# Will this change to a Trainium2 kernel pass its check?

The kernel runs 3 model parts in a row (beit, qwen317, starcoder3) on the 8 cores of one Trainium2 chip. It is written with Tile and Bass and kept as a source tree under src/, which a build step joins into one file. The check builds it, runs it in the instruction-level simulator with the race detector on, and compares the outputs with a reference. The source before the change passes.

## The change

~~~diff
--- a/src/qwen317/attention.py
+++ b/src/qwen317/attention.py
@@ -4,6 +4,7 @@
 from src.common.matmul import accumulate, flip
 from src.common.softmax import peak, weigh
 from src.common.stream import landed
+from src.common.warm import warm
 from src.qwen317.plan import part
 def score(k, at, m, turned):
     nc, s, t = k.nc, k.s, k.t
@@ -31,7 +32,7 @@
             last = nc.tensor.transpose(bank[:, i:i + 128], t.qp[:, 2 * m + e, r * 128:r * 128 + 128], t.ident[:])
     last.then_inc(s.pn, 1)
     by_act(k, t.qpts[:, m, :256 * b], bank[:, :256 * b], (s.pn, n + 1), s.fn[n % 4])
-    nc.tensor.wait_ge(s.fn[(n + 1) % 4], (n + 1) // 4)
+    warm(k, n + 1, 3)
     nc.tensor.wait_ge(s.fn[n % 4], n // 4 + 1)
     for e in range(2):
         for r in range(b):
--- a/src/schedule.py
+++ b/src/schedule.py
@@ -132,22 +132,25 @@
     at = q_qkv.product(k, at, 0, 8)
     at = q_qkv.rotate(k, at, 0)
     at = b_mlp.down(k, at, 1, 3, turned, 2)
-    n = at.n
-    at = q_qkv.turn(k, at, 0)
-    at = q_attn.score(k, at, 0, n)
-    at = q_qkv.product(k, at, 1, 8)
-    at = q_qkv.rotate(k, at, 1)
-    at = q_attn.mix(k, at, 0, u)
-    for eng in (nc.scalar, nc.vector):
-        for x in (5, 6):
-            eng.wait_ge(s.sent[x], 16)
-    at = q_attn.project(k, at, 0, at.n - 1, 10)
-    n = at.n
-    at = q_qkv.turn(k, at, 1)
-    at = q_attn.score(k, at, 1, n)
-    warm(k, at.n, 3)
-    at = q_attn.mix(k, at, 1, u + 2)
-    at = q_attn.project(k, at, 1, at.n - 1, 11)
+    warm(k, at.n, 4)
+    for m in range(2):
+        n = at.n
+        if m == 1:
+            at = q_qkv.product(k, at, 1, 8)
+            at = q_qkv.rotate(k, at, 1)
+            warm(k, at.n, 8)
+            n = at.n
+        at = q_qkv.turn(k, at, m)
+        warm(k, at.n, 3)
+        at = q_attn.score(k, at, m, n)
+        warm(k, at.n, 6)
+        at = q_attn.mix(k, at, m, u + 2 * m)
+        warm(k, at.n, 2)
+        if m == 0:
+            for eng in (nc.scalar, nc.vector):
+                for x in (5, 6):
+                    eng.wait_ge(s.sent[x], 16)
+        at = q_attn.project(k, at, m, at.n - 1, 10 + m)
     done, n = (s.pw, 2 * at.w), at.n
     at = b_mlp.up(k, at, 2, 4)
     at = q_tok.enter_sum(k, at, 0, 10)
~~~

## Review

The diff edits src/qwen317/attention.py, drops a wait on s.fn there and inserts warm calls. What do score, mix and project wait on and increment, and which banks do they write?

~~~text
$ cat -n src/qwen317/attention.py | sed -n '1,80p'
1	from src.common import exchange
2	from src.common.arena import narrow, narrow16, wide
3	from src.common.evac import by_act, by_dve
4	from src.common.matmul import accumulate, flip
5	from src.common.softmax import peak, weigh
6	from src.common.stream import landed
7	from src.qwen317.plan import part
8	def score(k, at, m, turned):
9	    nc, s, t = k.nc, k.s, k.t
10	    wd = (m + 1) * 128
11	    nc.tensor.wait_ge(s.fn[turned % 4], turned // 4 + 1)
12	    nc.tensor.wait_ge(s.cp, 6)
13	    for e in range(2):
14	        w = at.w + e
15	        nc.tensor.wait_ge(s.fw[w % 2], 2 * (w // 2))
16	        nc.tensor.matmul(wide(k, w)[:, :wd], t.qkt[:, e, m * 128:wd], t.qkt[:, 2, :wd], start=True, stop=False)
17	        nc.tensor.matmul(wide(k, w)[:, m * 128:wd], t.ident[:], t.mask[:], start=False, stop=True).then_inc(s.pw, 2)
18	    for e in range(2):
19	        peak(k, at.soft + e, at.w + e, wd, t.qp[:, 2 * m + e, :wd])
20	    for e in range(2):
21	        weigh(k, at.soft + e, at.w + e, t.qp[:, 2 * m + e, :wd])
22	    return at._replace(w=at.w + 2, soft=at.soft + 2)
23	def mix(k, at, m, u):
24	    nc, s, t, n, b = k.nc, k.s, k.t, at.n, m + 1
25	    bank = narrow16(k, n)
26	    nc.tensor.wait_ge(s.fn[n % 4], n // 4)
27	    nc.tensor.wait_ge(s.sp, u + 2)
28	    for e in range(2):
29	        for r in range(b):
30	            i = (e * b + r) * 128
31	            last = nc.tensor.transpose(bank[:, i:i + 128], t.qp[:, 2 * m + e, r * 128:r * 128 + 128], t.ident[:])
32	    last.then_inc(s.pn, 1)
33	    by_act(k, t.qpts[:, m, :256 * b], bank[:, :256 * b], (s.pn, n + 1), s.fn[n % 4])
34	    nc.tensor.wait_ge(s.fn[(n + 1) % 4], (n + 1) // 4)
35	    nc.tensor.wait_ge(s.fn[n % 4], n // 4 + 1)
36	    for e in range(2):
37	        for r in range(b):
38	            i = (e * b + r) * 128
39	            last = nc.tensor.matmul(narrow(k, n + 1)[:, e * 128:e * 128 + 128], t.qval[:, r, :], t.qpts[:, m, i:i + 128], start=r == 0, stop=r == m)
40	    last.then_inc(s.pn, 1)
41	    by_act(k, t.qmix[:, m, :], narrow(k, n + 1)[:, :256], (s.pn, n + 2), s.fn[(n + 1) % 4])
42	    return at._replace(n=n + 2)
43	def project(k, at, m, mixed, x):
44	    nc, s, t = k.nc, k.s, k.t
45	    landed(k, nc.tensor, "qo_w")
46	    nc.tensor.wait_ge(s.fn[mixed % 4], mixed // 4 + 1)
47	    for i in range(2):
48	        w = at.w + i
49	        nc.tensor.wait_ge(s.fw[w % 2], 2 * (w // 2))
50	        for h in range(2):
51	            cols, half = slice(1024 * i + 512 * h, 1024 * i + 512 * h + 512), slice(512 * h, 512 * h + 512)
52	            accumulate(k, wide(k, w)[:, half], lambda e: t.qmix[:, m, e * 128:e * 128 + 128], lambda e: t.qo_w[:, e, cols], 2).then_inc(s.pw, 1)
53	            (by_act if h else by_dve)(k, part(k, m)[:, cols], wide(k, w)[:, half], (s.pw, 2 * w + 1 + h), s.fw[w % 2])
54	    send(k, x, m, (at.w, at.w + 1))
55	    return at._replace(w=at.w + 2)
56	def send(k, x, m, ends):
57	    for w in ends:
58	        k.nc.gpsimd.wait_ge(k.s.fw[w % 2], 2 * (w // 2) + 2)
59	    exchange.scatter(k, x, k.t.qgot[:, m:m + 1, :], part(k, m)[:].unsqueeze(1))
~~~

The lines showed score waits on s.fn, s.cp and s.fw, mix on s.fn and s.sp, and mix writes narrow banks n and n+1; line 34 is the wait replaced by warm. Where is warm defined, and which other lines call it or define narrow, wide and part?

~~~text
$ grep -rnE 'warm|def (narrow|narrow16|wide|part|by_act|by_dve|peak|weigh|scatter|landed)\b' src
src/qwen317/plan.py:50:def part(k, m):
src/schedule.py:9:from src.common.warm import warm
src/schedule.py:56:    warm(k, 0, 20)
src/schedule.py:87:    warm(k, at.n, 2)
src/schedule.py:89:    warm(k, at.n, 2)
src/schedule.py:92:    warm(k, at.n, 3)
src/schedule.py:94:    warm(k, at.n, 3)
src/schedule.py:97:    warm(k, at.n, 2)
src/schedule.py:112:    warm(k, at.n, 4)
src/schedule.py:115:    warm(k, at.n, 4)
src/schedule.py:148:    warm(k, at.n, 3)
src/schedule.py:154:    warm(k, at.n, 2)
src/schedule.py:161:    warm(k, at.n, 2)
src/schedule.py:192:        warm(k, at.n, 5)
src/schedule.py:195:        warm(k, at.n, 3)
src/schedule.py:197:        warm(k, at.n, 3)
src/common/warm.py:2:def warm(k, n, count):
src/common/arena.py:22:def wide(k, w):
src/common/arena.py:24:def narrow(k, n):
src/common/arena.py:27:def narrow16(k, n):
src/common/stream.py:14:def landed(k, eng, *names):
src/common/evac.py:1:def by_act(k, out, bank, full, free):
src/common/evac.py:4:def by_dve(k, out, bank, full, free):
src/common/vectors.py:11:def wide(v, c):
src/common/exchange.py:1:def scatter(k, x, out, in_):
src/common/softmax.py:3:def peak(k, u, w, width, p):
src/common/softmax.py:11:def weigh(k, u, w, p):
src/beit/attention.py:8:from src.common.warm import warm
src/beit/attention.py:54:    warm(k, at.n, 9)
src/beit/attention.py:71:            warm(k, last, 2 - 3 * i)
src/beit/qkv.py:8:from src.common.warm import warm
src/beit/qkv.py:25:            warm(k, at.n + done, 2)
~~~

The list showed warm defined at src/common/warm.py:2, wide, narrow and narrow16 at src/common/arena.py:22-27 and part at src/qwen317/plan.py:50. Which bank does warm write, and does it wait on s.fn before writing, as removed line 34 did?

~~~text
$ cat -n src/common/warm.py | sed -n '1,30p'
1	from src.common.arena import narrow
2	def warm(k, n, count):
3	    nc, s = k.nc, k.s
4	    nc.tensor.wait_ge(s.fn[n % 4], n // 4)
5	    for _ in range(count):
6	        nc.tensor.matmul(narrow(k, n), k.t.ident[:], k.t.zeros[:], start=True, stop=True)
~~~

warm waits at line 4 on s.fn[n % 4] for n // 4, the same wait as removed line 34 when given n + 1, then writes narrow(k, n). How does src/schedule.py order turn, score, product, rotate and mix around the hunk?

~~~text
$ cat -n src/schedule.py | sed -n '100,166p'
100	    at = b_mlp.enter_finish(k, at, 4, rest)
101	    b_mlp.activate(k, 0, made[0])
102	    made.append(at.n)
103	    at = b_mlp.up(k, at, 4, 3)
104	    b_mlp.activate(k, 1, made[1])
105	    for i, m in enumerate(last):
106	        at = mlp_down(k, at, m, i, made[i], i)
107	        b_mlp.send(k, 5 + i, (m,), (at.w - 1,))
108	    merge(k, w, 8, range(3, 8))
109	    tables.build(k)
110	    y = t.by[:, 48:, :]
111	    norm.table(k)
112	    warm(k, at.n, 4)
113	    at = b_mlp.leave(k, at, (5, 6), last)
114	    at = norm.rms_sum(k, at, y)
115	    warm(k, at.n, 4)
116	    at = q_tok.arrive(k, at, 8, y)
117	    for m in (0, 1):
118	        made.append(at.n)
119	        at = b_mlp.up(k, at, m, 4)
120	        b_mlp.activate(k, 2 + m, made[2 + m])
121	    at = mlp_down(k, at, 0, 2, made[2], 2)
122	    norm.table(k)
123	    n = at.n
124	    return b_mlp.turn(k, at, 3, made[3]), n
125	def mlp_down(k, at, m, i, made, sent):
126	    n = at.n
127	    at = b_mlp.turn(k, at, i, made)
128	    return b_mlp.down(k, at, m, i, n, sent)
129	def qwen_attention(k, at, turned):
130	    nc, s, t = k.nc, k.s, k.t
131	    u, before = at.soft, at.n - 1
132	    at = q_qkv.product(k, at, 0, 8)
133	    at = q_qkv.rotate(k, at, 0)
134	    at = b_mlp.down(k, at, 1, 3, turned, 2)
135	    n = at.n
136	    at = q_qkv.turn(k, at, 0)
137	    at = q_attn.score(k, at, 0, n)
138	    at = q_qkv.product(k, at, 1, 8)
139	    at = q_qkv.rotate(k, at, 1)
140	    at = q_attn.mix(k, at, 0, u)
141	    for eng in (nc.scalar, nc.vector):
142	        for x in (5, 6):
143	            eng.wait_ge(s.sent[x], 16)
144	    at = q_attn.project(k, at, 0, at.n - 1, 10)
145	    n = at.n
146	    at = q_qkv.turn(k, at, 1)
147	    at = q_attn.score(k, at, 1, n)
148	    warm(k, at.n, 3)
149	    at = q_attn.mix(k, at, 1, u + 2)
150	    at = q_attn.project(k, at, 1, at.n - 1, 11)
151	    done, n = (s.pw, 2 * at.w), at.n
152	    at = b_mlp.up(k, at, 2, 4)
153	    at = q_tok.enter_sum(k, at, 0, 10)
154	    warm(k, at.n, 2)
155	    at = q_tok.enter_finish(k, at, 0, 13)
156	    b_mlp.activate(k, 4, n, before)
157	    at = mlp_down(k, at, 2, 4, n, 2)
158	    b_mlp.send(k, 12, (0, 1, 2), [at.w - 1])
159	    norm.table(k)
160	    at = q_tok.enter_sum(k, at, 1, 11)
161	    warm(k, at.n, 2)
162	    at = q_tok.enter_finish(k, at, 1, 14)
163	    at = b_mlp.leave(k, at, (12,), (0, 1, 2))
164	    at = rows(k, at, t.by[:], t.brows[:], (s.nd, at.dve), (by_act, by_act))
165	    return at, done, (at.n - 2, at.n - 1)
166	def qwen_mlp(k, at, attention_done, y0):
~~~

The same lines left open what product, rotate and turn of q_qkv, named in the hunk, do. Which tiles do they write and what do they wait on in src/qwen317/qkv.py?

~~~text
$ cat -n src/qwen317/qkv.py | sed -n '1,60p'
1	from src.common.arena import narrow16, wide
2	from src.common.evac import by_act
3	from src.common.matmul import accumulate, flip
4	from src.common.types import AF, OP
5	def product(k, at, m, x):
6	    nc, s, t, w = k.nc, k.s, k.t, at.w
7	    nc.tensor.wait_ge(s.got[x], 16)
8	    nc.tensor.wait_ge(s.gd, 8)
9	    nc.tensor.wait_ge(s.fw[w % 2], 2 * (w // 2))
10	    accumulate(k, wide(k, w)[:, :512], lambda j: t.qz[:, m * 128:m * 128 + 128, j], lambda j: t.qqkv_w[:, j, :], 8).then_inc(s.pw, 2)
11	    nc.scalar.wait_ge(s.pw, 2 * w + 2)
12	    nc.scalar.copy(t.qn[:, m].rearrange("t h d -> t (h d)"), wide(k, w)[:, :384]).then_inc(s.ra, 1)
13	    nc.scalar.copy(t.qval[:, m, :], wide(k, w)[:, 384:512]).then_inc(s.fw[w % 2], 2)
14	    return at._replace(w=w + 1)
15	def rotate(k, at, m):
16	    nc, s, t = k.nc, k.s, k.t
17	    qk, v, sw, ms, rd, ra = t.qn[:, m], t.qv[:, m], t.qsw[:, m], t.qms[:, m], 3 * m, 4 * m + 1
18	    nc.scalar.wait_ge(s.ra, ra)
19	    for h in range(3):
20	        last = nc.scalar.activation(t.qjunk[:, m, h], qk[:, h], AF.Square, accum_out=ms[:, h:h + 1])
21	    last.then_inc(s.ra, 1)
22	    nc.scalar.wait_ge(s.ra, ra + 1)
23	    nc.scalar.activation(ms, ms, AF.Ln, bias=t.eps[:, 0:1], scale=1.0 / 128).then_inc(s.ra, 1)
24	    nc.scalar.wait_ge(s.ra, ra + 2)
25	    nc.scalar.activation(ms, ms, AF.Exp, scale=-0.5).then_inc(s.ra, 1)
26	    nc.vector.wait_ge(s.ra, ra)
27	    nc.vector.wait_ge(s.cd, 14)
28	    nc.vector.tensor_tensor(sw[:, :, :64], qk[:, :, 64:], t.qsg[:, m, :, :64], op=OP.mult)
29	    nc.vector.tensor_tensor(sw[:, :, 64:], qk[:, :, :64], t.qsg[:, m, :, 64:], op=OP.mult)
30	    nc.vector.tensor_tensor(v, qk, t.qcg[:, m], op=OP.mult).then_inc(s.rd, 1)
31	    nc.vector.wait_ge(s.rd, rd + 1)
32	    nc.vector.tensor_tensor(v, v, sw, op=OP.add).then_inc(s.rd, 1)
33	    nc.vector.wait_ge(s.rd, rd + 2)
34	    nc.vector.wait_ge(s.ra, ra + 3)
35	    nc.vector.tensor_tensor(t.qrot[:, m, :].rearrange("t (h d) -> t h d", h=3), v, ms.unsqueeze(2).to_broadcast([128, 3, 128]), op=OP.mult).then_inc(s.rd, 1)
36	    return at
37	def turn(k, at, m):
38	    n = at.n
39	    k.nc.tensor.wait_ge(k.s.rd, 3 * m + 3)
40	    flip(k, n, k.t.qrot[:, m, :], 3)
41	    by_act(k, k.t.qkt[:, :, m * 128:m * 128 + 128], narrow16(k, n)[:, :384].rearrange("p (h q) -> p h q", h=3), (k.s.pn, n + 1), k.s.fn[n % 4])
42	    return at._replace(n=n + 1)
~~~

Half 1's product (lines 10-13) and rotate now follow project 0. Hazards: part(k, 0) may overwrite qz, qn or weights still to be read; s.fw or s.ra counts may shift; scatter 10 leaves earlier. Where does src/qwen317/plan.py, which defines part, place these tiles?

~~~text
$ cat -n src/qwen317/plan.py | sed -n '1,60p'
1	from src.common import arena
2	from src.common.arena import stack
3	from src.common.stream import by_features, by_rows
4	from src.common.types import BF, F32
5	VECTORS = ("qwen317_g_a", "qwen317_g_m", "starcoder3_g_m", "starcoder3_b_m")
6	STARTS = (0, 16, 32, 56, 80)
7	A = arena.ACTS
8	ROWS = [
9	    *stack(4_096, 0, 9, ("qvec", [128, 80], BF), ("qvecf", [128, 80], F32), ("qms", [128, 2, 3], F32), ("qy", [128, 32, 16], BF)),
10	    *stack(arena.QWEN_W, 0, 3, ("qqkv_w", [128, 16, 512], BF), ("qo_w", [128, 2, 2048], BF)),
11	    *stack(arena.QWEN_W + 24_576, 0, 5, ("qgu_w", [128, 2, 16, 768], BF)),
12	    *stack(arena.QWEN_W + 73_728, 4, 5, ("qdown_w", [128, 6, 2048], BF)),
13	    *stack(arena.QWEN_W + 73_728, 2, 3, ("qn", [128, 2, 3, 128], F32), ("qsw", [128, 2, 3, 128], F32), ("qrot", [128, 2, 384], BF),
14	           ("qjunk", [128, 2, 3, 128], BF), ("qv", [128, 2, 3, 128], F32), ("qkt", [128, 3, 256], BF), ("qval", [128, 2, 128], BF),
15	           ("qp", [128, 4, 256], BF), ("qpts", [128, 2, 512], BF), ("qmix", [128, 2, 256], BF)),
16	    *stack(A + 62_720, 0, 3, ("qcg", [128, 2, 3, 128], F32), ("qsg", [128, 2, 3, 128], F32), ("qcs", [128, 2, 2, 64], BF), ("qg", [128, 2, 128], BF)),
17	    *stack(A + 62_720, 5, 9, ("qrows", [33, 3072], BF)),
18	    *stack(A + 42_752, 2, 3, ("qz", [128, 256, 8], BF)),
19	    *stack(A + 42_752, 4, 5, ("qhall", [128, 256, 16], BF)),
20	    *stack(A + 50_944, 2, 5, ("qhs", [128, 32, 16], BF), ("qzs", [128, 32, 8], BF)),
21	    *stack(A + 52_480, 2, 6, ("qx", [128, 32, 16], F32)),
22	    *stack(A + 16_384, 3, 6, ("qgot", [128, 2, 2048], BF)),
23	    *stack(A + 30_720, 3, 6, ("qpart0", [128, 2048], BF)),
24	    *stack(A + 6_144, 3, 6, ("qpart1", [128, 2048], BF)),
25	    *stack(arena.BEIT_W, 5, 5, ("qact", [128, 2, 768], F32), ("qhr", [128, 2, 768], BF), ("qhidt", [128, 2, 768], BF)),
26	]
27	def loads(k, part, gate=None):
28	    ins, t = k.ins, k.t
29	    half = lambda i, n, h: by_features(t.qgu_w[:, i, 8 * h:8 * h + 8, :], ins[f"qwen317_w_{n}"], h)
30	    if part == 0:
31	        for n, a, b in (("q", 0, 256), ("k", 256, 384), ("v", 384, 512)):
32	            w = ins[f"qwen317_w_{n}"].rearrange("(h p j) n -> h p j n", p=128, j=8)
33	            yield f"qw{n}", [(t.qqkv_w[:, 8 * h:8 * h + 8, a:b], w[h]) for h in range(2)], gate
34	    elif part == 1:
35	        yield "qo_w", by_rows(t.qo_w, ins["qwen317_w_o"], 1024), gate
36	        yield "qwgate", half(0, "gate", 0) + half(0, "gate", 1), gate
37	    elif part < 4:
38	        yield f"qwup{part - 2}", half(1, "up", part - 2), gate
39	    else:
40	        yield "qdown", by_rows(t.qdown_w, ins["qwen317_w_down"], 1024), gate
41	def small(k, eng):
42	    ins, t, sem = k.ins, k.t, k.s.vec2
43	    for i, n in enumerate(("cos", "sin")):
44	        eng.dma_start(t.qcs[:, i], ins[f"qwen317_{n}"].rearrange("(m t) d -> t m d", t=128)).then_inc(sem, 16)
45	    for i, n in enumerate(("g_qn", "g_kn")):
46	        eng.dma_start(t.qg[:, i], ins[f"qwen317_{n}"][:].unsqueeze(0).to_broadcast([128, 128])).then_inc(sem, 16)
47	def vec(k, name):
48	    i = VECTORS.index(name)
49	    return k.t.qvecf[:, STARTS[i]:STARTS[i + 1]]
50	def part(k, m):
51	    return (k.t.qpart0, k.t.qpart1)[m]
~~~

qz spans A+42752 to 46848 (256*8*2 bytes), qpart0 A+30720 to 34816 and qgot A+16384 to 24576 (2*2048*2 bytes), so project 0 and qz do not share bytes. Which other tiles does stack put in these ranges, and in which stages?

~~~text
$ grep -rnE 'stack\(|^A = |_W = |ACTS = ' src
src/starcoder3/plan.py:7:    *stack(14_848, 0, 9, ("srow", [1, 768], BF)),
src/starcoder3/plan.py:8:    *stack(6_144, 0, 9, ("pick", [33, 32], BF)),
src/starcoder3/plan.py:9:    *stack(Q, 4, 7, ("sup0_w", [128, 16, 768], BF)),
src/starcoder3/plan.py:10:    *stack(arena.BEIT_W + 12_288, 5, 7, ("sup1_w", [128, 8, 768], BF)),
src/starcoder3/plan.py:11:    *stack(Q + 36_864, 6, 7, ("sdown_w", [128, 6, 3072], BF)),
src/starcoder3/plan.py:12:    *stack(A + 10_240, 5, 6, ("shall0", [128, 128, 24], BF)),
src/starcoder3/plan.py:13:    *stack(A + 24_576, 5, 7, ("shall1", [128, 128, 24], BF)),
src/starcoder3/plan.py:14:    *stack(A + 37_376, 5, 7, ("sx", [128, 32, 24], F32), ("shs", [128, 32, 24], BF)),
src/starcoder3/plan.py:15:    *stack(Q + 86_016, 6, 7, ("shr", [128, 2, 768], BF)),
src/starcoder3/plan.py:16:    *stack(A, 7, 7, ("spart", [128, 2, 3072], BF), ("shidt", [128, 2, 768], BF)),
src/starcoder3/plan.py:17:    *stack(A + 42_752, 7, 7, ("srows", [16, 6, 1024], BF)),
src/starcoder3/plan.py:18:    *stack(Q + 73_728, 7, 7, ("sgot", [128, 2, 3072], BF)),
src/starcoder3/plan.py:19:    *stack(arena.BEIT_W, 7, 7, *((f"sout{i}", [128, 1024], BF) for i in range(6))),
src/qwen317/plan.py:7:A = arena.ACTS
src/qwen317/plan.py:9:    *stack(4_096, 0, 9, ("qvec", [128, 80], BF), ("qvecf", [128, 80], F32), ("qms", [128, 2, 3], F32), ("qy", [128, 32, 16], BF)),
src/qwen317/plan.py:10:    *stack(arena.QWEN_W, 0, 3, ("qqkv_w", [128, 16, 512], BF), ("qo_w", [128, 2, 2048], BF)),
src/qwen317/plan.py:11:    *stack(arena.QWEN_W + 24_576, 0, 5, ("qgu_w", [128, 2, 16, 768], BF)),
src/qwen317/plan.py:12:    *stack(arena.QWEN_W + 73_728, 4, 5, ("qdown_w", [128, 6, 2048], BF)),
src/qwen317/plan.py:13:    *stack(arena.QWEN_W + 73_728, 2, 3, ("qn", [128, 2, 3, 128], F32), ("qsw", [128, 2, 3, 128], F32), ("qrot", [128, 2, 384], BF),
src/qwen317/plan.py:16:    *stack(A + 62_720, 0, 3, ("qcg", [128, 2, 3, 128], F32), ("qsg", [128, 2, 3, 128], F32), ("qcs", [128, 2, 2, 64], BF), ("qg", [128, 2, 128], BF)),
src/qwen317/plan.py:17:    *stack(A + 62_720, 5, 9, ("qrows", [33, 3072], BF)),
src/qwen317/plan.py:18:    *stack(A + 42_752, 2, 3, ("qz", [128, 256, 8], BF)),
src/qwen317/plan.py:19:    *stack(A + 42_752, 4, 5, ("qhall", [128, 256, 16], BF)),
src/qwen317/plan.py:20:    *stack(A + 50_944, 2, 5, ("qhs", [128, 32, 16], BF), ("qzs", [128, 32, 8], BF)),
src/qwen317/plan.py:21:    *stack(A + 52_480, 2, 6, ("qx", [128, 32, 16], F32)),
src/qwen317/plan.py:22:    *stack(A + 16_384, 3, 6, ("qgot", [128, 2, 2048], BF)),
src/qwen317/plan.py:23:    *stack(A + 30_720, 3, 6, ("qpart0", [128, 2048], BF)),
src/qwen317/plan.py:24:    *stack(A + 6_144, 3, 6, ("qpart1", [128, 2048], BF)),
src/qwen317/plan.py:25:    *stack(arena.BEIT_W, 5, 5, ("qact", [128, 2, 768], F32), ("qhr", [128, 2, 768], BF), ("qhidt", [128, 2, 768], BF)),
src/common/arena.py:4:FIXED, BEIT_W, ACTS, QWEN_W = 0, 18_432, 43_008, 113_664
src/common/arena.py:5:def stack(offset, born, dies, *items):
src/common/consts.py:3:ROWS = stack(
src/common/consts.py:6:) + stack(13_824, 0, 9, ("zeros", [128, 512], BF))
src/beit/plan.py:8:    *stack(1_920, 0, 9, ("bvec", [128, 64], BF), ("bvecf", [128, 64], F32), ("lsbo", [128, 8], F32), ("lsbd", [128, 8], F32),
src/beit/plan.py:11:    *stack(arena.BEIT_W, 0, 1, ("bqkv_w", [128, 3, 8, 128], BF), ("bo_w", [128, 1024], BF)),
src/beit/plan.py:12:    *stack(arena.BEIT_W + 8_192, 0, 4, ("bup_w", [128, 8, 512], BF), ("bdown_w", [128, 4, 1024], BF)),
src/beit/plan.py:13:    *stack(arena.ACTS, 0, 0, ("bx", [128, 5, 1024], BF), ("bh0", [128, 8, 640], BF), ("bxn", [128, 2, 1024], BF)),
src/beit/plan.py:14:    *stack(arena.ACTS, 1, 5, ("bgot_r", [128, 3, 1024], BF)),
src/beit/plan.py:15:    *stack(arena.ACTS + 6_144, 1, 2, ("bgot_l", [128, 2, 1024], BF)),
src/beit/plan.py:16:    *stack(arena.ACTS + 10_240, 1, 4, ("bhall_r", [128, 384, 8], BF)),
(53 lines in all)
~~~

The arena lines behind the wide banks and the narrow banks, of which warm uses the narrow ones, are still unread, as are the engine waits in scatter, peak, weigh and by_act. What do wide and narrow in src/common index?

~~~text
$ grep -rnE '(wait_ge|then_inc|psum|bank|return k\.|def (scatter|gather|peak|weigh|by_|wide|narrow|accumulate|flip|landed))' src/common
src/common/norm.py:10:    nc.tensor.wait_ge(s.fn[n % 4], n // 4)
src/common/norm.py:11:    nc.tensor.wait_ge(s.nd, step)
src/common/norm.py:12:    nc.tensor.matmul(narrow(k, n)[:, :t], k.t.ones[:], k.t.nsum[:, :t], start=True, stop=True).then_inc(s.pn, 1)
src/common/norm.py:16:    nc.scalar.wait_ge(s.pn, n + 1)
src/common/norm.py:17:    nc.scalar.activation(r, narrow(k, n)[:, :t], AF.Ln, bias=k.t.eps[:, eps:eps + 1], scale=1.0 / d).then_inc(s.fn[n % 4], 1)
src/common/norm.py:18:    nc.scalar.wait_ge(s.fn[n % 4], n // 4 + 1)
src/common/norm.py:19:    nc.scalar.activation(r, r, AF.Exp, scale=-0.5).then_inc(s.na, 1)
src/common/norm.py:22:    nc.vector.wait_ge(s.nd, at.dve)
src/common/norm.py:23:    nc.vector.tensor_reduce(k.t.nsum[:, :x.shape[1]], x, axis=AX.X, op=OP.add).then_inc(s.nd, 1)
src/common/norm.py:30:    nc.vector.wait_ge(s.pn, n + 1)
src/common/norm.py:31:    nc.vector.scalar_tensor_tensor(cent, wide(narrow(k, n)[:, :t], c), -1.0 / d, x, op0=OP.mult, op1=OP.add).then_inc(s.fn[n % 4], 1)
src/common/norm.py:32:    nc.vector.wait_ge(s.fn[n % 4], n // 4 + 1)
src/common/norm.py:33:    nc.vector.tensor_tensor(sq, cent, cent, op=OP.mult).then_inc(s.nd, 1)
src/common/norm.py:34:    nc.vector.wait_ge(s.nd, q + 1)
src/common/norm.py:35:    nc.vector.tensor_reduce(k.t.nsum[:, :t], sq, axis=AX.X, op=OP.add).then_inc(s.nd, 1)
src/common/norm.py:42:    nc.vector.wait_ge(s.nd, q)
src/common/norm.py:43:    nc.vector.tensor_tensor(sq, cent, long(g, t), op=OP.mult).then_inc(s.nd, 1)
src/common/norm.py:45:    nc.vector.wait_ge(s.na, at.norm + 1)
src/common/norm.py:46:    nc.vector.wait_ge(s.nd, q + 1)
src/common/norm.py:47:    nc.vector.tensor_tensor(sq, sq, wide(k.t.nrstd[:, :t], c), op=OP.mult).then_inc(s.nd, 1)
src/common/norm.py:48:    nc.vector.wait_ge(s.nd, q + 2)
src/common/norm.py:49:    nc.vector.tensor_tensor(out, sq, long(b, t), op=OP.add).then_inc(s.nd, 1)
src/common/norm.py:55:    nc.vector.wait_ge(s.nd, q)
src/common/norm.py:56:    nc.vector.tensor_tensor(sq, x, x, op=OP.mult).then_inc(s.nd, 1)
src/common/norm.py:57:    nc.vector.wait_ge(s.nd, q + 1)
src/common/norm.py:58:    nc.vector.tensor_reduce(k.t.nsum[:, :t], sq, axis=AX.X, op=OP.add).then_inc(s.nd, 1)
src/common/norm.py:66:        nc.vector.tensor_tensor(xg, x, long(g, t), op=OP.mult).then_inc(s.nd, 1)
src/common/norm.py:69:    nc.vector.wait_ge(s.na, at.norm + 1)
src/common/norm.py:70:    nc.vector.wait_ge(s.nd, q)
src/common/norm.py:71:    nc.vector.tensor_tensor(out, x, wide(k.t.nrstd[:, :t], c), op=OP.mult).then_inc(s.nd, 1)
src/common/warm.py:4:    nc.tensor.wait_ge(s.fn[n % 4], n // 4)
src/common/arena.py:22:def wide(k, w):
src/common/arena.py:23:    return k.psum[:, w % 2 * 1024:w % 2 * 1024 + 1024]
src/common/arena.py:24:def narrow(k, n):
src/common/arena.py:26:    return k.psum[:, b * 512:b * 512 + 512]
src/common/arena.py:27:def narrow16(k, n):
src/common/gains.py:5:        k.nc.scalar.activation(w[:, b], w[:, b], AF.Copy, scale=g[:, b:b + 1]).then_inc(k.s.ga, 1)
src/common/gains.py:6:        k.nc.vector.tensor_scalar(w[:, c], w[:, c], g[:, c:c + 1], None, op0=OP.mult).then_inc(k.s.gv, 1)
src/common/gains.py:10:        nc.gpsimd.wait_ge(s.ga, c + 1)
src/common/gains.py:11:        nc.gpsimd.wait_ge(s.gv, c + 1)
(97 lines in all)
~~~

wide uses w % 2 and narrow a bank of 512; zeros is 0-9 and bgot_r begins at ACTS in stages 1-5, but the list stopped at src/beit/plan.py:16. Which later rows lie on qz, qpart0 or qgot, and until when?

~~~text
$ cat -n src/beit/plan.py | sed -n '6,40p'
6	VECTORS = ("g_a", "b_a", "b_o", "ls_a", "g_m", "b_m", "b_down", "ls_m")
7	ROWS = [
8	    *stack(1_920, 0, 9, ("bvec", [128, 64], BF), ("bvecf", [128, 64], F32), ("lsbo", [128, 8], F32), ("lsbd", [128, 8], F32),
9	           ("mx", [128, 4], F32), ("rs", [128, 4], F32), ("nsum", [128, 48], F32), ("nrstd", [128, 48], F32),
10	           ("bst", [128, 2, 2, 6], F32), ("bmv", [128, 5, 2], F32), ("brs", [128, 5], F32), ("brow", [1, 512], BF)),
11	    *stack(arena.BEIT_W, 0, 1, ("bqkv_w", [128, 3, 8, 128], BF), ("bo_w", [128, 1024], BF)),
12	    *stack(arena.BEIT_W + 8_192, 0, 4, ("bup_w", [128, 8, 512], BF), ("bdown_w", [128, 4, 1024], BF)),
13	    *stack(arena.ACTS, 0, 0, ("bx", [128, 5, 1024], BF), ("bh0", [128, 8, 640], BF), ("bxn", [128, 2, 1024], BF)),
14	    *stack(arena.ACTS, 1, 5, ("bgot_r", [128, 3, 1024], BF)),
15	    *stack(arena.ACTS + 6_144, 1, 2, ("bgot_l", [128, 2, 1024], BF)),
16	    *stack(arena.ACTS + 10_240, 1, 4, ("bhall_r", [128, 384, 8], BF)),
17	    *stack(arena.ACTS + 16_384, 1, 2, ("bhall_l", [128, 256, 8], BF)),
18	    *stack(arena.ACTS + 20_480, 1, 1, ("bpts", [128, 2, 640], BF), ("bmix", [128, 128], BF)),
19	    *stack(arena.ACTS + 24_576, 0, 4, ("bpart_r", [128, 3, 1024], BF)),
20	    *stack(arena.ACTS + 30_720, 0, 2, ("bpart_l", [128, 2, 1024], BF)),
21	    *stack(arena.ACTS + 34_816, 0, 5, ("bxt", [128, 80, 8], F32)),
22	    *stack(arena.ACTS + 37_376, 0, 4, ("bhs", [128, 80, 8], BF)),
23	    *stack(arena.ACTS + 38_656, 0, 1, ("bqkv", [128, 5, 384], BF), ("bqkt", [128, 3, 640], BF), ("bpos", [128, 2, 1152], BF), ("bp", [128, 2, 2, 640], BF)),
24	    *stack(arena.ACTS + 38_656, 2, 4, ("bhr", [128, 2, 512], BF), ("bhidt", [128, 2, 512], BF)),
25	    *stack(arena.ACTS + 56_064, 0, 0, ("bxr", [80, 1024], BF), ("bbias", [1, 384], BF)),
26	    *stack(12_288, 0, 0, ("bbiasf", [128, 384], F32)),
27	    *stack(arena.ACTS + 56_064, 1, 7, ("nx", [128, 512], F32), ("nsq", [128, 512], F32)),
28	    *stack(16_384, 2, 9, ("by", [128, 80, 8], BF)),
29	    *stack(arena.ACTS + 60_160, 5, 9, ("brows", [80, 1024], BF)),
30	]
31	def loads(k, part):
32	    ins, t = k.ins, k.t
33	    x = lambda m: (f"bx{m}", [(t.bx[:, m, :], ins["beit_x"][m * 128:m * 128 + 128, :])], None)
34	    if part == 0:
35	        yield x(0)
36	        yield x(1)
37	        for i, n in enumerate("qkv"):
38	            yield f"bw{n}", [(t.bqkv_w[:, i], ins[f"beit_w_{n}"].rearrange("(p j) n -> p j n", j=8))], None
39	        for m in range(2, 5):
40	            yield x(m)
~~~

bpart_l shares bytes with qpart0, still behind the sent waits, and bhall_l with qgot. src/qwen317/plan.py:19 puts qhall on qz. From schedule lines 153-155: does enter_sum or enter_finish in tokens.py let another core's qhall write wait for product 1?

~~~text
$ cat -n src/qwen317/tokens.py | sed -n '1,50p'
1	from src.common import exchange, norm
2	from src.common.matmul import fold
3	from src.common.types import OP
4	from src.qwen317.plan import vec
5	def arrive(k, at, x, y):
6	    nc, s, t = k.nc, k.s, k.t
7	    at = norm.rms_finish(k, at, y, None, 1024, 0, t.qzs[:])
8	    nc.gpsimd.wait_ge(s.nd, at.dve)
9	    exchange.gather(k, x, spread(t.qz[:]), t.qzs[:].rearrange("p (m t) c -> p m (t c)", t=16))
10	    nc.vector.tensor_copy(t.qx[:].rearrange("p t (h j) -> p t h j", h=2), y.unsqueeze(2).to_broadcast([128, 32, 2, 8])).then_inc(s.nd, 1)
11	    return at._replace(dve=at.dve + 1)
12	def enter_sum(k, at, m, x):
13	    nc, s, t, n = k.nc, k.s, k.t, at.n
14	    own = slice(16 * m, 16 * m + 16)
15	    nc.tensor.wait_ge(s.got[x], 16)
16	    sums = fold(k, n, [t.qgot[:, m, :]], 16)
17	    nc.vector.wait_ge(s.nd, at.dve)
18	    nc.vector.wait_ge(s.pn, n + 1)
19	    nc.vector.tensor_tensor(t.qx[:, own, :], t.qx[:, own, :], sums, op=OP.add).then_inc(s.fn[n % 4], 1)
20	    nc.vector.wait_ge(s.fn[n % 4], n // 4 + 1)
21	    return norm.rms_sum(k, at._replace(n=n + 1), t.qx[:, own, :])
22	def enter_finish(k, at, m, x):
23	    nc, s, t = k.nc, k.s, k.t
24	    own = slice(16 * m, 16 * m + 16)
25	    at = norm.rms_finish(k, at, t.qx[:, own, :], vec(k, "qwen317_g_m"), 2048, 0, t.qhs[:, own, :])
26	    nc.gpsimd.wait_ge(s.nd, at.dve)
27	    exchange.gather(k, x, spread(t.qhall[:])[:, m:m + 1], t.qhs[:, own, :].rearrange("p (m t) c -> p m (t c)", t=16))
28	    return at
29	def leave(k, at, m, x_in):
30	    nc, s, t, n = k.nc, k.s, k.t, at.n
31	    own = slice(16 * m, 16 * m + 16)
32	    nc.tensor.wait_ge(s.got[x_in], 16)
33	    sums = fold(k, n, [t.qgot[:, m, :]], 16)
34	    nc.vector.wait_ge(s.pn, n + 1)
35	    nc.vector.tensor_tensor(t.qy[:, own, :], t.qx[:, own, :], sums, op=OP.add).then_inc(s.fn[n % 4], 1)
36	    nc.vector.wait_ge(s.fn[n % 4], n // 4 + 1)
37	    return at._replace(n=n + 1)
38	def spread(hall):
39	    return hall.rearrange("p (m r t) c -> p m r (t c)", r=8, t=16)
~~~

The same placement of qhall on qz depends on how messages travel between cores. Does exchange.py, imported in src/qwen317/attention.py, write other cores' tiles directly, and does its scatter or gather wait for anything the receiving core does?

~~~text
$ cat -n src/common/exchange.py | sed -n '1,40p'
1	def scatter(k, x, out, in_):
2	    return k.nc.gpsimd.remote_dma_broadcast_einops(
3	        out, in_, remote_sem=k.s.got[x], local_sem=k.s.sent[x], rearrange="R (S p) m f -> S (R p) m f", sizes={"p": 16})
4	def gather(k, x, out, in_):
5	    return k.nc.gpsimd.remote_dma_broadcast_einops(
6	        out, in_, remote_sem=k.s.got[x], local_sem=k.s.sent[x], repeat="R p m f -> S p m R f")
7	def gather_rows(k, x, out, in_):
8	    return k.nc.gpsimd.remote_dma_broadcast_einops(
9	        out, in_, remote_sem=k.s.got[x], local_sem=k.s.sent[x], repeat="R (m p) f -> S m R p f", sizes={"p": 16})
10	def gather_tokens(k, x, out, in_):
11	    return k.nc.gpsimd.remote_dma_broadcast_einops(
12	        out, in_, remote_sem=k.s.got[x], local_sem=k.s.sent[x], repeat="R p f -> S (R p) f")
13	def grant(k, c):
14	    return k.nc.gpsimd.remote_sem_update_broadcast(remote_sem=k.s.credit[c], local_sem=k.s.credit_sent[c])
~~~

enter_sum waits on got[x] alone from other cores, and enter_finish's gather writes qhall half 0 with a wait on s.nd; scatter and gather wait for nothing at the receiver, but exchange.py:13 defines grant. Does src/ use grant, credit or another got wait between scatter 10 and gather 13?

~~~text
$ grep -rnE 'grant\(|credit|s\.got\[' src
src/starcoder3/tokens.py:29:            nc.tensor.wait_ge(s.got[x_in], 16)
src/starcoder3/mlp.py:12:        nc.tensor.wait_ge(s.got[x], 16)
src/qwen317/tokens.py:15:    nc.tensor.wait_ge(s.got[x], 16)
src/qwen317/tokens.py:32:    nc.tensor.wait_ge(s.got[x_in], 16)
src/qwen317/mlp.py:11:        nc.tensor.wait_ge(s.got[x], 16)
src/qwen317/qkv.py:7:    nc.tensor.wait_ge(s.got[x], 16)
src/schedule.py:20:        done |= {(k.s.got[21], 16): [getattr(t, n)[:] for n in star.UNDER_OUT]}
src/schedule.py:21:        done |= {(k.s.got[19 + i], 16): [k.y[i][:, :]] for i in range(2)}
src/schedule.py:22:        done |= {(k.s.got[27 + i], 16): [getattr(t, f"sout{i}")[:]] for i in range(6)}
src/schedule.py:43:        nc.gpsimd.wait_ge(s.credit_sent[c], 16)
src/schedule.py:75:    exchange.grant(k, 0)
src/schedule.py:76:    nc.gpsimd.wait_ge(s.credit[0], 16)
src/schedule.py:169:    stream.issue(k, qwen.loads(k, 4, (s.got[14], 16)))
src/schedule.py:172:    nc.gpsimd.wait_ge(s.got[14], 16)
src/schedule.py:183:        stream.issue(k, star.loads(k, part, ((s.pw, 2 * at.w), (s.got[18], 16))))
src/schedule.py:189:    exchange.grant(k, 1)
src/schedule.py:218:    nc.gpsimd.wait_ge(s.credit[1], 16)
src/common/exchange.py:3:        out, in_, remote_sem=k.s.got[x], local_sem=k.s.sent[x], rearrange="R (S p) m f -> S (R p) m f", sizes={"p": 16})
src/common/exchange.py:6:        out, in_, remote_sem=k.s.got[x], local_sem=k.s.sent[x], repeat="R p m f -> S p m R f")
src/common/exchange.py:9:        out, in_, remote_sem=k.s.got[x], local_sem=k.s.sent[x], repeat="R (m p) f -> S m R p f", sizes={"p": 16})
src/common/exchange.py:12:        out, in_, remote_sem=k.s.got[x], local_sem=k.s.sent[x], repeat="R p f -> S (R p) f")
src/common/exchange.py:13:def grant(k, c):
src/common/exchange.py:14:    return k.nc.gpsimd.remote_sem_update_broadcast(remote_sem=k.s.credit[c], local_sem=k.s.credit_sent[c])
src/common/sems.py:21:        credit=many("credit", 6), credit_sent=many("credit_sent", 6),
src/beit/mlp.py:14:        nc.tensor.wait_ge(k.s.got[x], 16)
src/beit/mlp.py:29:    nc.tensor.wait_ge(s.got[x], 16)
src/beit/mlp.py:64:        k.nc.tensor.wait_ge(k.s.got[x], 16)
~~~

The last result shows no grant between the two: the listed grants stand at src/schedule.py:75 and 189, outside the attention function at 129-165, and the listed got waits give none on x = 11 before gather 13. A remaining question is whether the check reports the qhall write of another core against the qz read of product 1.

## Verdict

1. The change moves product 1 and rotate 1 behind project 0 and its scatter 10, and adds warm calls.
2. Removed wait on s.fn: closed. warm.py:4 with n + 1 is the same wait. Each warm waits for the earlier round of its bank, issued ahead in program order.
3. s.fw: closed for product 1. score 1 takes the next two wide tiles, and attention.py:15 waits for the one with product's parity, so qval is covered before mix 1.
4. qpart0 on bpart_l: the waits on sent[5] and sent[6] still precede project 0. qgot on bhall_l: likely safe, since project 0 still follows got[8] in product 0; its readers were not read. Softmax counts were not read and stay open; their order is unchanged.
5. qz and qhall both start at A+42752 (plan.py:18-19). Half 0 of qhall is 128*16*2 = 4096 bytes, exactly qz's 256*8*2. gather 13 (tokens.py:27) writes it on every core.
6. Before, a core's scatter 10 followed its qz reads (qkv.py:10) through project 0, so got[10] at tokens.py:15 meant that all peers had finished qz.
7. Now scatter 10 precedes product 1. A sender's gather 13 follows its own product 1, but nothing makes it wait for a peer's: scatter 11 is awaited only later, at enter_sum 1, and the grants lie elsewhere.
8. This weighs most: a remote write unordered with the qz read, a data race.

Forecast: data race.

## The check

~~~text
tile_stack_beit_qwen317_starcoder3.py: 33 modules, 1300 lines
E   concourse.bass_interp.WorkerRaceCondition: Worker process crashed during simulation: 1 (exit code 1), 2 (exit code 1), 3 (exit code 1), 4 (exit code 1), 5 (exit code 1), 6 (exit code 1), 7 (exit code 1), 8 (exit code 1)
E   Worker 1 raised bass_rust.RaceCondition: Multi-core race on timed_kernel/qhall_168: prior op issued by core 0, current op issued by core 6 (detected on core 0)
E   WRITE(timed_kernel/qhall_168) without proper synchronization with prior op READ(timed_kernel/qz_167) which is core 0 PE instruction #522, but this WRITE is only synchronized with core 0 PE instructions through #521.
E   Prior Instruction I-1695 :  PE Matmult wait:S[fw1]>=18 out=[dt.float32@psum_set+1024:[[4096, 128], [1, 512]]] in=[dt.bfloat16@timed_kernel/qqkv_w_148_set:[[8192, 128], [1, 512]], dt.bfloat16@timed_kernel/qz_167_set+1024:[[2048, 128], [8, 128]]] start_tensor_calc=True stop_tensor_calc=False tile_size=(128, 128) tile_position=(0, 0)  layer=timed_kernel
E   Current Instruction I-1883 :  PL RemoteDMABroadcastHostgenTriggerAnt wait:S[nd]>=25 out=[dt.bfloat16@timed_kernel/qhall_168_set:[[4096, 128], [1, 2048]]] in=[dt.bfloat16@timed_kernel/qhs_169_set:[[512, 128], [1, 256]]] contiguous_bytes=512 remote_sem=153 remote_sem_name=got13 local_sem_update=SyncUpdate(sync_type='semaphore', id=197, ant_name='sent13', update_mode='sem-add-imm', update_value=16, update_reg=None) src_stride_d=0 src_stride_i=262144 src_stride_j=0 dst_stride_s=512 dst_stride_i=262144 dst_stride_j=0 dim_i=128 dim_j=1 dst_shared=False cce=0 cce_dtype=0 replica_group_size=8 port_peer_only=False  layer=timed_kernel
E   Prior READ AP: PhysicalAccessPattern(ap=[[2048, 128], [8, 128]], offset=1024, dtype=dt.bfloat16, dynamic_ap_info=None, memref='timed_kernel/qz_167', memsetref='timed_kernel/qz_167_set', shape_register=None, bass_ap=None)
E   Current WRITE AP: PhysicalAccessPattern(ap=[[4096, 128], [1, 256]], offset=1536, dtype=dt.bfloat16, dynamic_ap_info=None, memref='timed_kernel/qhall_168', memsetref='timed_kernel/qhall_168_set', shape_register=None, bass_ap=None)
E   Shadow view of prior READ:871
E   Shadow view of current WRITE:971
E   Prior Instruction Traceback:
E     File "test_sim_stack_beit_qwen317_starcoder3.py", line 1161, in test_tile_stack_beit_qwen317_starcoder3
E       _rtest()
E     File "test_sim_stack_beit_qwen317_starcoder3.py", line 867, in test_tile_stack_beit_qwen317_starcoder3
E       _ret = tile_stack_beit_qwen317_starcoder3_kernel(tc, ins, outs)
E     File "src/main.py:14, in tile_stack_beit_qwen317_starcoder3_kernel
E       schedule__run(tc, ins, outs)
E     File "src/schedule.py:27, in schedule__run
E       at, attention_done, y0 = schedule__qwen_attention(k, at, turned)
E     File "src/schedule.py:139, in schedule__qwen_attention
E       at = qwen317_qkv__product(k, at, 1, 8)
E     File "src/qwen317/qkv.py:10, in qwen317_qkv__product
E       common_matmul__accumulate(k, common_arena__wide(k, w)[:, :512], lambda j: t.qz[:, m * 128:m * 128 + 128, j], lambda j: t.qqkv_w[:, j, :], 8).then_inc(s.pw, 2)
E     File "src/common/matmul.py:5, in common_matmul__accumulate
E       last = nc.tensor.matmul(out, left(j), right(j), start=j == 0, stop=j == n - 1 and row is None)
E   Current Instruction Traceback:
E     File "test_sim_stack_beit_qwen317_starcoder3.py", line 1161, in test_tile_stack_beit_qwen317_starcoder3
E       _rtest()
E     File "test_sim_stack_beit_qwen317_starcoder3.py", line 867, in test_tile_stack_beit_qwen317_starcoder3
E       _ret = tile_stack_beit_qwen317_starcoder3_kernel(tc, ins, outs)
E     File "src/main.py:14, in tile_stack_beit_qwen317_starcoder3_kernel
E       schedule__run(tc, ins, outs)
E     File "src/schedule.py:27, in schedule__run
E       at, attention_done, y0 = schedule__qwen_attention(k, at, turned)
E     File "src/schedule.py:158, in schedule__qwen_attention
E       at = qwen317_tokens__enter_finish(k, at, 0, 13)
E     File "src/qwen317/tokens.py:27, in qwen317_tokens__enter_finish
E       common_exchange__gather(k, x, qwen317_tokens__spread(t.qhall[:])[:, m:m + 1], t.qhs[:, own, :].rearrange("p (m t) c -> p m (t c)", t=16))
E     File "src/common/exchange.py:5, in common_exchange__gather
E       return k.nc.gpsimd.remote_dma_broadcast_einops(
E     File "concourse/bass.py", line 830, in remote_dma_broadcast_einops
E   (The other workers' errors are in this exception's `raised`, and on stderr.)
1 failed
~~~

## Finding the cause

The output answers yes: the gather 13 write to qhall by core 6 races with core 0's qz read from src/qwen317/qkv.py:10, called at src/schedule.py:139. What are the exact lines of the changed loop around 139, and which point after score 0 precedes project 0 for product 1?

~~~text
$ cat -n src/schedule.py | sed -n '129,166p'
129	def qwen_attention(k, at, turned):
130	    nc, s, t = k.nc, k.s, k.t
131	    u, before = at.soft, at.n - 1
132	    at = q_qkv.product(k, at, 0, 8)
133	    at = q_qkv.rotate(k, at, 0)
134	    at = b_mlp.down(k, at, 1, 3, turned, 2)
135	    warm(k, at.n, 4)
136	    for m in range(2):
137	        n = at.n
138	        if m == 1:
139	            at = q_qkv.product(k, at, 1, 8)
140	            at = q_qkv.rotate(k, at, 1)
141	            warm(k, at.n, 8)
142	            n = at.n
143	        at = q_qkv.turn(k, at, m)
144	        warm(k, at.n, 3)
145	        at = q_attn.score(k, at, m, n)
146	        warm(k, at.n, 6)
147	        at = q_attn.mix(k, at, m, u + 2 * m)
148	        warm(k, at.n, 2)
149	        if m == 0:
150	            for eng in (nc.scalar, nc.vector):
151	                for x in (5, 6):
152	                    eng.wait_ge(s.sent[x], 16)
153	        at = q_attn.project(k, at, m, at.n - 1, 10 + m)
154	    done, n = (s.pw, 2 * at.w), at.n
155	    at = b_mlp.up(k, at, 2, 4)
156	    at = q_tok.enter_sum(k, at, 0, 10)
157	    warm(k, at.n, 2)
158	    at = q_tok.enter_finish(k, at, 0, 13)
159	    b_mlp.activate(k, 4, n, before)
160	    at = mlp_down(k, at, 2, 4, n, 2)
161	    b_mlp.send(k, 12, (0, 1, 2), [at.w - 1])
162	    norm.table(k)
163	    at = q_tok.enter_sum(k, at, 1, 11)
164	    warm(k, at.n, 2)
165	    at = q_tok.enter_finish(k, at, 1, 14)
166	    at = b_mlp.leave(k, at, (12,), (0, 1, 2))
~~~

The read answers: lines 145-147 run score, warm and mix in the loop, and project 0 with its scatter 10 follows at 153, so a point after 146 lies ahead of it. Does the check pass with product 1 and rotate 1 placed there, as before the change, and the loop and warm calls kept?

The message names a write of qhall by core 6 (gather 13, src/qwen317/tokens.py:27 from src/schedule.py:158) that is not ordered with core 0's PE read of qz in product 1 (src/qwen317/qkv.py:10 from src/schedule.py:139). Both tiles begin at A+42752 (src/qwen317/plan.py:18-19). Gather 13 follows got[10] from the peers (src/qwen317/tokens.py:15), which says that their scatter 10 has been sent. Before the change product 1 stood ahead of project 0 on the tensor engine, so scatter 10 also meant that qz had been read. The change moved product 1 into the m == 1 branch, after project 0 at line 153, so a peer may write qhall while qz half 1 is still being read.

~~~diff
--- a/src/schedule.py
+++ b/src/schedule.py
@@ -136,14 +136,14 @@
     for m in range(2):
         n = at.n
         if m == 1:
-            at = q_qkv.product(k, at, 1, 8)
-            at = q_qkv.rotate(k, at, 1)
             warm(k, at.n, 8)
-            n = at.n
         at = q_qkv.turn(k, at, m)
         warm(k, at.n, 3)
         at = q_attn.score(k, at, m, n)
         warm(k, at.n, 6)
+        if m == 0:
+            at = q_qkv.product(k, at, 1, 8)
+            at = q_qkv.rotate(k, at, 1)
         at = q_attn.mix(k, at, m, u + 2 * m)
         warm(k, at.n, 2)
         if m == 0:
~~~

The check likely passes: product 1 reads qz ahead of project 0 on the tensor engine, so got[10] again covers that read on each peer before gather 13 writes qhall. The order of wide banks is the earlier one, and the warm calls keep their waits on s.fn.

~~~text
tile_stack_beit_qwen317_starcoder3.py: 33 modules, 1300 lines
Relative error of output 0 in the simulator: 3.371e-03
Relative error of output 1 in the simulator: 4.970e-03
Relative error of output 2 in the simulator: 5.536e-03
1 passed
~~~

The fix was run again with one part left out at a time (lines of the changed kernel):
- src/schedule.py:139: needed; without it: E   concourse.bass_interp.WorkerRaceCondition: Worker process crashed during simulation: 1 (exit code 1), 2 (exit code 1), 3 (exit code 1), 4 (exit code 1), 5 (exit code 1), 6 (exit code 1), 7 (exit c
- src/schedule.py:142: not needed, the check passes without it.
- src/schedule.py:147: needed; without it: E   concourse.bass_interp.DeadlockException: Deadlock detected!

What is left of the fix, which passes:

~~~diff
--- a/src/schedule.py
+++ b/src/schedule.py
@@ -136,14 +136,15 @@
     for m in range(2):
         n = at.n
         if m == 1:
-            at = q_qkv.product(k, at, 1, 8)
-            at = q_qkv.rotate(k, at, 1)
             warm(k, at.n, 8)
             n = at.n
         at = q_qkv.turn(k, at, m)
         warm(k, at.n, 3)
         at = q_attn.score(k, at, m, n)
         warm(k, at.n, 6)
+        if m == 0:
+            at = q_qkv.product(k, at, 1, 8)
+            at = q_qkv.rotate(k, at, 1)
         at = q_attn.mix(k, at, m, u + 2 * m)
         warm(k, at.n, 2)
         if m == 0:
~~~

## Why

In src/qwen317/plan.py, qz and qhall both start at A + 42_752. Product 1 reads half 1 of qz on the tensor engine (src/qwen317/qkv.py:10), and gather 13 (src/qwen317/tokens.py:27) writes half 0 of qhall on other cores, which covers those bytes. Gather 13 comes after the wait on got[10], which scatter 10 of project 0 raises. The change put product 1 behind project 0, so got[10] no longer covered that read; the RaceCondition names core 6's qhall write and core 0's qz read. With product 1 and rotate 1 ahead of mix 0 again and the warm calls kept, the check passed; the runs do not separate moving product from moving rotate. Here the arrival of scatter 10 covered a peer's read of qz where that read stood ahead of project 0, and not where it stood behind.

Read before the verdict: src/qwen317/attention.py:1-80, src/common/warm.py:1-30, src/schedule.py:100-166, src/qwen317/qkv.py:1-60, src/qwen317/plan.py:1-60, src/beit/plan.py:6-40, src/qwen317/tokens.py:1-50, src/common/exchange.py:1-40.
